# Will this change to a Trainium2 kernel pass its check?

The kernel runs 3 model parts in a row (fnetl, yuan, dsdec) on the 8 cores of one Trainium2 chip. It is written with Tile and Bass and kept as a source tree under src/, which a build step joins into one file. The check builds it, runs it in the instruction-level simulator with the race detector on, and compares the outputs with a reference. The source before the change passes.

## The change

~~~diff
--- a/src/common/constants.py
+++ b/src/common/constants.py
@@ -1,19 +1,21 @@
 import numpy as np
 from concourse import mybir
-from src.common.layout import vector
+from src.common.layout import cols
 from src.common.stream import Load
 COPY = mybir.ActivationFunctionType.Copy
 IDENT, TURN_Y, TURN_D, CAUSAL, BLOCKS = 0, 128, 256, 384, 512
 MASKED = -float(2**100)
+_ROWS = (
+    ("fnetl_g_a0", 1), ("fnetl_b_a0", 1), ("fnetl_b_m0down", 1), ("fnetl_g_b0", 1), ("fnetl_b_b0", 1), ("fnetl_g_a0", 1),
+    ("yuan_g_a", 2), ("yuan_g_m", 2), ("dsdec_g_a", 2), ("dsdec_g_m", 2),
+)
 VECTORS = {}
-_COLUMNS = (
-    ("fnetl_g_a0", 8, 8), ("fnetl_b_a0", 8, 8), ("fnetl_b_m0up", 4, 4), ("fnetl_b_m0down", 8, 8), ("fnetl_g_b0", 8, 8), ("fnetl_b_b0", 8, 8),
-    ("yuan_g_a", 16, 8), ("yuan_g_m", 16, 8), ("dsdec_g_a", 16, 8), ("dsdec_g_m", 16, 8),
-)
 _at = 0
-for _name, _blocks, _span in _COLUMNS:
-    VECTORS[_name] = (_at, _blocks, _span)
-    _at += _blocks
+for _name, _count in _ROWS:
+    VECTORS[_name] = (8 * _at, 8 * _count)
+    _at += _count
+NROWS = _at
+HIDDEN_BIAS = 8 * NROWS
 def tables():
     t = np.zeros((128, 640), np.float32)
     t[:, :128] = np.eye(128)
@@ -26,15 +28,19 @@
         t[32 * b : 32 * b + 32, BLOCKS + b] = 1.0
     return t
 def vec(kit, name, first=0, count=None):
-    at, blocks, _ = VECTORS[name]
+    at, blocks = VECTORS[name]
     return kit.arena["VECB"][:, at + first : at + first + (blocks if count is None else count)]
-def vector_loads(kit, layer):
-    return [vector(kit, name, at, span) for name, (at, _, span) in VECTORS.items() if name.startswith(layer)]
 def start_tables(kit, engine):
-    a = kit.arena
+    a, ins, at = kit.arena, kit.ins, 0
     table = kit.nc.inline_tensor(tables(), name="tables")
     kit.stream.start(Load("IDF", a["IDF"], a["IDF"][:], table[:, 0:128]))
-    kit.stream.aside(engine, [Load("TABF", a["TABF"], a["TABF"][:], table[:, 128:640]), *vector_loads(kit, "fnetl")])
+    loads = [Load("TABF", a["TABF"], a["TABF"][:], table[:, 128:640])]
+    for name, count in _ROWS:
+        loads.append(Load("VROWS", a["VROWS"], a["VROWS"][at : at + count, :], ins[name][:].rearrange("(r w) -> r w", w=1024)))
+        at += count
+    twice = ins["fnetl_b_m0up"][:].unsqueeze(0).to_broadcast([2, 512])
+    loads.append(Load("VROWS", a["VROW4"], a["VROW4"][:, :], twice))
+    kit.stream.aside(engine, loads)
 def cast_tables(kit):
     nc, dve, a, hold = kit.nc, kit.dve, kit.arena, kit.stream.hold
     hold(nc.vector, "IDF")
@@ -42,7 +48,20 @@
     nc.vector.memset(a["ONES_B"][:], 1.0)
     nc.vector.memset(a["EPS"][:], 1e-6)
     return identity
-def cast_rest(kit):
-    kit.stream.hold(kit.nc.vector, "TABF")
-    kit.dve.tick(kit.nc.vector.tensor_copy(kit.arena["CB"][:, 128:640], kit.arena["TABF"][:]))
+def turn_vectors(kit, bank):
+    nc, pe, dve, a = kit.nc, kit.pe, kit.dve, kit.arena
+    kit.stream.hold(nc.vector, "TABF")
+    dve.tick(nc.vector.tensor_copy(a["CB"][:, 128:640], a["TABF"][:]))
+    kit.stream.hold(nc.tensor, "TABF")
+    turned = a.bank(bank, HIDDEN_BIAS + 8, dtype=mybir.dt.bfloat16)
+    for k in range(8):
+        nc.tensor.transpose(turned[:, NROWS * k : NROWS * k + NROWS], a["VROWS"][:NROWS, cols(k)], a["CB"][:NROWS, :NROWS])
+    for m in range(4):
+        at = HIDDEN_BIAS + 2 * m
+        ins = nc.tensor.transpose(turned[:, at : at + 2], a["VROW4"][:, cols(m, 4, 512)], a["CB"][:2, :2])
+    pe.hold(nc.vector, pe.tick(ins))
+    vecb, rows = a["VECB"], turned[:, :HIDDEN_BIAS].rearrange("p (k r) -> p r k", r=NROWS)
+    nc.vector.tensor_copy(vecb[:, :HIDDEN_BIAS].rearrange("p (r k) -> p r k", k=8), rows)
+    pairs = turned[:, HIDDEN_BIAS:].rearrange("p (m two) -> p m two", two=2)
+    dve.tick(nc.vector.tensor_copy(vecb[:, HIDDEN_BIAS : HIDDEN_BIAS + 4], pairs[:, :, 0]))
 
--- a/src/common/fold.py
+++ b/src/common/fold.py
@@ -1,13 +1,14 @@
 from concourse import mybir
 def part_view(kit, part, blocks):
     return kit.arena[f"OUT{part}"][:].rearrange("p s (m t) -> p s m t", m=blocks)
-def receive(kit, part, bank, *, cols=320, before=None):
-    nc, a = kit.nc, kit.arena
-    got, out = a[f"IN{part}"], a.bank(bank, cols)
-    if before is not None:
-        identity = a["CB"][:, :128] if before.dtype == mybir.dt.bfloat16 else a["IDF"][:]
-        nc.tensor.matmul(out, identity, before, start=True, stop=False)
+def start(kit, bank, residual):
+    identity = kit.arena["CB"][:, :128] if residual.dtype == mybir.dt.bfloat16 else kit.arena["IDF"][:]
+    kit.nc.tensor.matmul(kit.arena.bank(bank, 320), identity, residual, start=True, stop=False)
+def receive(kit, s, part, bank):
+    nc, a, got = kit.nc, kit.arena, kit.arena[f"IN{part}"]
     for r in range(8):
-        ins = nc.tensor.matmul(out, a["CB"][:, :128], got[:, r, :], start=before is None and r == 0, stop=r == 7)
-    return kit.pe.tick(ins)
+        ins = nc.tensor.matmul(a.bank(bank, 320), a["CB"][:, :128], got[:, r, :], start=False, stop=r == 7)
+    count = kit.pe.tick(ins)
+    s.ends(kit.pe, got)
+    return count
 
--- a/src/common/kit.py
+++ b/src/common/kit.py
@@ -17,4 +17,8 @@
         self.exchange = Exchange(tc)
     def section(self, name):
         return Section(self, name)
+    def warm(self, bank, microseconds):
+        a, nc = self.arena, self.nc
+        for _ in range(round(microseconds / 0.22)):
+            nc.tensor.matmul(a.bank(bank, 512), a["ONES_B"][:], a["CB"][:, 0:512], start=True, stop=True)
 
--- a/src/common/layout.py
+++ b/src/common/layout.py
@@ -9,8 +9,8 @@
         at, step = first // 128, span // pieces
         out += [Load(key or place, a, a[:, at + i : at + i + step, :], whole[:, i : i + step, :]) for i in range(0, span, step)]
     return out
-def vector(kit, name, at, span=8):
-    src, vecb = kit.ins[name], kit.arena["VECB"]
-    blocks = src.shape[0] // 128
-    return Load(name, vecb, vecb[:, at : at + blocks].rearrange("p (h k) -> p h k", k=span), src[:].rearrange("(h p k) -> p h k", p=128, k=span))
+def zero_tail(engine, t):
+    last = t.shape[1] - 1
+    engine.memset(t[32:64, last, :], 0.0)
+    return engine.memset(t[64:128, last, :], 0.0)
 
--- a/src/common/plan.py
+++ b/src/common/plan.py
@@ -14,8 +14,9 @@
     "CB": ("K", 0, (128, 640), bf),
     "ONES_B": ("K", 1280, (128, 128), bf),
     "IDF": ("K", 1536, (128, 128), f32),
-    "VECB": ("K", 2048, (128, 108), bf),
-    "TURN3": ("K", 2272, (128, 2), bf),
+    "VECB": ("K", 2048, (128, 116), bf),
+    "TURN3": ("K", 2304, (128, 2), bf),
+    "YGA": ("K", 2336, (128, 16), f32),
     "EPS": ("K", 2528, (128, 1), f32),
     "COS2": ("K", 2560, (128, 320), bf),
     "SIN2": ("K", 3200, (128, 320), bf),
@@ -30,6 +31,8 @@
     "PT": ("C", 4160, (128, 8, 2, 80), bf),
     "XO": ("C", 6720, (128, 1024), bf),
     "TABF": ("C", 8768, (128, 512), f32),
+    "VROWS": ("C", 15168, (14, 1024), bf),
+    "VROW4": ("C", 17216, (2, 512), bf),
     "CSN": ("C", 11584, (128, 2, 3, 128), bf),
     "Y0R": ("C", 13120, (128, 1024), bf),
     "WU1": ("D", 0, (128, 8, 512), bf),
@@ -77,7 +80,6 @@
     "WU3": ("A", 21888, (128, 16, 684), bf),
     "LATT": ("B", 0, (128, 4, 3, 1024), bf),
     "ROTT": ("B", 24576, (128, 3, 1024), bf),
-    "WD3": ("C", 0, (128, 6, 2048), bf),
     "WQ3": ("D", 0, (128, 16, 384), bf),
     "WKV": ("D", 12288, (128, 16, 72), bf),
     "LAT": ("F", 0, (128, 3, 8, 512), bf),
--- a/src/dsdec/loads.py
+++ b/src/dsdec/loads.py
@@ -1,4 +1,4 @@
-from src.common import constants, layout
+from src.common import layout
 from src.common.stream import Load
 from src.dsdec.config import HID, KC, MINE, TILES
 def cache(kit):
@@ -16,7 +16,7 @@
 def latent(kit, place, name):
     return Load(place, kit.arena[place], kit.arena[place][:], kit.ins[name][:, :, :].rearrange("(p k) h e -> p k (h e)", k=KC))
 def plan(kit):
-    a, ins, out = kit.arena, kit.ins, constants.vector_loads(kit, "dsdec") + angles(kit) + cache(kit)
+    a, ins, out = kit.arena, kit.ins, angles(kit) + cache(kit)
     out += [latent(kit, "WUK", "dsdec_w_uk"), latent(kit, "WUV", "dsdec_w_uv")]
     out += layout.load(kit, "WQ3", "dsdec_w_q") + layout.load(kit, "WKV", "dsdec_w_kv")
     src = ins["dsdec_w_o"]
@@ -24,7 +24,7 @@
     gate, up = layout.load(kit, "WG3", "dsdec_w_gate", 2), layout.load(kit, "WU3", "dsdec_w_up", 2)
     for pair in zip(gate, up):
         out += pair
-    wd, src = a["WD3"], ins["dsdec_w_down"]
+    wd, src = a["WDN"], ins["dsdec_w_down"]
     out += [Load("WD3", wd, wd[:, k, :], src[128 * k : 128 * k + 128, :]) for k in range(5)]
     return out + [Load("WD3", wd, wd[: HID - 640, 5, :], src[640:HID, :])]
 
--- a/src/dsdec/stage_attend.py
+++ b/src/dsdec/stage_attend.py
@@ -87,6 +87,7 @@
         placed = dve.tick(nc.vector.tensor_copy(queries, got))
         dve.hold(nc.tensor, placed)
         counts = scores(kit)
+        kit.stream.feed(until="WD3", after=(pe, counts[0]))
         dve.hold(nc.tensor, new_token.run(kit, 5, 7, 3))
         counts.append(new_score(kit))
         done, fresh, rate = softmax(kit, counts)
--- a/src/dsdec/stage_ffn.py
+++ b/src/dsdec/stage_ffn.py
@@ -1,5 +1,5 @@
 from concourse import mybir
-from src.common.layout import cols
+from src.common.layout import cols, zero_tail
 from src.dsdec import small_norm
 from src.dsdec.config import B, FT, KD, LAST
 ACTF, MULT = mybir.ActivationFunctionType, mybir.AluOpType.mult
@@ -7,7 +7,9 @@
     nc, a, pe, act, dve = kit.nc, kit.arena, kit.pe, kit.act, kit.dve
     with kit.section("dsdec_ffn") as s:
         ident, total = a["CB"][:, :128], a.bank(0, KD * B)
-        nc.tensor.matmul(total, ident, a["GX"][:, LAST, :], start=True, stop=False)
+        pe.tick(nc.tensor.matmul(total, ident, a["GX"][:, LAST, :], start=True, stop=False))
+        s.ends(pe, a["GX"])
+        dve.tick(zero_tail(nc.vector, a["HID3"]))
         for r in range(8):
             ins = nc.tensor.matmul(total, ident, a["GO"][:, r, :], start=False, stop=r == 7)
         x4 = total.rearrange("p (m t) -> p m t", m=KD)
@@ -26,6 +28,7 @@
             if name == "WG3":
                 pe.hold(nc.scalar, pe.tick(ins))
         pe.hold(nc.vector, pe.tick(ins))
+        dve.chain()
         parts = ((slice(0, 128), slice(0, 5)), (slice(0, FT[5][1]), slice(5, 6)))
         for rows, m in parts:
             gated = act.tick(nc.scalar.activation(a["SG3"][rows, m, :], gate[rows, m, :], ACTF.Silu))
@@ -34,13 +37,11 @@
         dve.hold(nc.tensor, made)
         out = a.bank(3, KD * B).rearrange("p (m t) -> p m t", m=KD)
         for m in range(KD):
-            for k, (first, count) in enumerate(FT):
-                ins = nc.tensor.matmul(
-                    out[:, m, :], a["WD3"][:count, k, cols(m)], a["HID3"][:count, k, :], start=k == 0, stop=k == len(FT) - 1
-                )
+            for k in range(len(FT)):
+                ins = nc.tensor.matmul(out[:, m, :], a["WDN"][:, k, cols(m)], a["HID3"][:, k, :], start=k == 0, stop=k == len(FT) - 1)
         pe.hold(nc.scalar, pe.tick(ins))
         act.tick(nc.scalar.copy(a["FS"][:], out))
-        s.ends(pe, *a.get("GX", "GO", "CB", "SQ3", "ONES_B", "H3T", "WG3", "WU3", "HID3", "WD3"))
+        s.ends(pe, *a.get("GO", "CB", "SQ3", "ONES_B", "H3T", "WG3", "WU3", "HID3", "WDN"))
         s.ends(act, *a.get("SQ3", "LNR", "EPS", "SG3", "FS"))
         s.ends(dve, *a.get("X4", "HT3", "H3T", "LNR", "VECB", "SG3", "HID3"))
         s.ends_all(pe, act, dve)
--- a/src/dsdec/stage_queries.py
+++ b/src/dsdec/stage_queries.py
@@ -18,6 +18,7 @@
         for j, (first, count) in enumerate(((0, 128), (192, 128), (128, 64), (320, 64))):
             ins = contract(kit, heads[:count, j, :], a["WQ3"], first, count, h)
         pe.hold(nc.scalar, pe.tick(ins))
+        kit.stream.feed(12, after=(pe, 1))
         nc.scalar.copy(a["QB"][:, 0:2, :], heads[:, 0:2, :])
         raw = act.tick(nc.scalar.copy(a["QB"][:64, 2:4, :], heads[:64, 2:4, :]))
         down = a.bank(1, B, rows=DOWN)
--- a/src/fnetl/dft.py
+++ b/src/fnetl/dft.py
@@ -61,5 +61,7 @@
                 )
                 if last and m % 4 == 3:
                     pe.tick(ins)
+        if k == KD - 3:
+            pe.tick(ins)
     return pe.n - 1, pe.n
 
--- a/src/fnetl/loads.py
+++ b/src/fnetl/loads.py
@@ -1,4 +1,4 @@
-from src.common import constants, layout
+from src.common import layout
 from src.common.stream import Load
 from src.fnetl.config import KD, KF, KT
 def plan(kit):
--- a/src/fnetl/stage_ffn.py
+++ b/src/fnetl/stage_ffn.py
@@ -1,6 +1,6 @@
 from concourse import mybir
 from src.common import fold, norm
-from src.common.constants import vec
+from src.common.constants import HIDDEN_BIAS, vec
 from src.common.layout import cols
 from src.fnetl.config import KD, KF, ROWS
 from src.yuan.prepare import FoldHalves
@@ -24,8 +24,9 @@
         for k in range(KD):
             ins = nc.tensor.matmul(sums[:, m : m + 1], a["WU1"][:, k, hidden(m)], column[:, k : k + 1], start=k == 0, stop=k == KD - 1)
     pe.hold(nc.vector, pe.tick(ins))
-    return dve.tick(nc.vector.tensor_tensor(out, sums, vec(kit, "fnetl_b_m0up"), ALU.add)), out
-def up(kit, bias_done, bias):
+    own = a["VECB"][:, HIDDEN_BIAS : HIDDEN_BIAS + KF]
+    return dve.tick(nc.vector.tensor_tensor(out, sums, own, ALU.add)), out
+def up(kit, bias_done, bias, folds):
     nc, a, pe, act, dve = kit.nc, kit.arena, kit.pe, kit.act, kit.dve
     filled = []
     dve.hold(nc.tensor, bias_done)
@@ -45,8 +46,9 @@
                 for h in range(2):
                     ins = nc.scalar.activation(a["H1"][:, m, HALF * h : HALF * h + HALF], a.bank(2 * m + h, HALF), GELU, bias=bias[:, m : m + 1])
                 filled.append(act.tick(ins))
+                folds.steps(1)
     return filled
-def down(kit, s, filled, fold_step):
+def down(kit, s, filled, folds):
     nc, a, pe, act, dve = kit.nc, kit.arena, kit.pe, kit.act, kit.dve
     free = []
     for m in range(KD):
@@ -73,9 +75,7 @@
         if m % 4 == 3:
             s.ends(act, a[f"OUT{m // 4}"])
             s.ends(dve, a[f"OUT{m // 4}"])
-        if m < KD - 1:
-            fold_step(m)
-    fold_step(KD - 1)
+        folds.steps(2 if m % 2 else 1)
 def run(kit):
     nc, a, pe, act, dve, pool = kit.nc, kit.arena, kit.pe, kit.act, kit.dve, kit.pool
     with kit.section("fnetl_ffn") as s:
@@ -83,18 +83,18 @@
         s.ends(pool, *a.get("X1R", "CV", "STAT", "LNR"))
         bias_done, bias = hidden_bias(kit)
         nc.scalar.preload_act_table(GELU)
-        filled = up(kit, bias_done, bias)
+        kit.warm(5, BIAS_BANK - 1)
         kit.stream.feed(until="WV", after=(pe, 2))
         kit.stream.feed(24)
+        folds = FoldHalves(kit, ("WK", "WQ", "WV"))
+        folds.steps(KD)
+        filled = up(kit, bias_done, bias, folds)
         s.ends(pe, *a.get("IN0", "IN1", "WU1"))
-        for place in ("WK", "WQ"):
-            halves = FoldHalves(kit, place)
-            for k in range(KD):
-                halves.step(k)
-        down(kit, s, filled, FoldHalves(kit, "WV").step)
+        down(kit, s, filled, folds)
         nc.scalar.preload_act_table_set(norm.TABLES)
-        s.ends(pe, *a.get("H1", "WD1", "VECB"))
-        s.ends(act, *a.get("H1", "STAT"))
+        folds.steps(3 * KD)
+        s.ends(pe, *a.get("H1", "WD1", "VECB", "ONES_B", "CB"))
+        s.ends(act, *a.get("H1", "STAT", "WK", "WQ", "WV", "FOLD", "YGA"))
         s.ends(dve, *a.get("STAT", "VECB", "WK", "WQ", "WV", "FOLD"))
         s.ends_all(pe, act, dve)
 
--- a/src/fnetl/stage_norm.py
+++ b/src/fnetl/stage_norm.py
@@ -8,7 +8,10 @@
     nc, a, pe, act, dve = kit.nc, kit.arena, kit.pe, kit.act, kit.dve
     with kit.section("fnetl_norm") as s:
         residual = [a["X1R"][:, 4 * h : 4 * h + 4, :].rearrange("p m t -> p (m t)") for h in range(2)]
-        full = [fold.receive(kit, part, part, before=residual[part]) for part in range(2)]
+        for part in range(2):
+            fold.start(kit, part, residual[part])
+        kit.warm(5, 3)
+        full = [fold.receive(kit, s, part, part) for part in range(2)]
         sums = [a.bank(6, 80), a.bank(7, 80)]
         count, rate = norm.centered(kit, full, [a.bank(0, 320), a.bank(1, 320)], sums, vec(kit, "fnetl_g_b0"))
         act.hold(nc.vector, count)
@@ -29,7 +32,7 @@
             ins = nc.tensor.transpose(rows[:, 128 * m : 128 * m + 128], a["Y0T"][:, m, :], a["CB"][:, :128])
         pe.hold(nc.scalar, pe.tick(ins))
         act.tick(nc.scalar.copy(a["Y0R"][:ROWS, :].rearrange("r (p m) -> r m p", m=KD), rows.rearrange("r (m p) -> r m p", m=KD)))
-        s.ends(pe, *a.get("CB", "IDF", "X1R", "IN0", "IN1", "VB", "SQ", "SQ2", "ONES_B", "Y0T"))
+        s.ends(pe, *a.get("CB", "IDF", "X1R", "VB", "SQ", "SQ2", "ONES_B", "Y0T"))
         s.ends(act, *a.get("VB", "VS", "CV", "SQ", "LNR", "Y0T", "Y0R", "EPS", "SQ2"))
         s.ends(dve, *a.get("VB", "VS", "CV", "LNR", "Y0T", "VECB"))
         s.ends_all(pe, act, dve)
--- a/src/fnetl/stage_rows.py
+++ b/src/fnetl/stage_rows.py
@@ -1,17 +1,23 @@
 from concourse import mybir
 from src.common import constants, norm
 from src.common.constants import vec
+from src.common.layout import zero_tail
 from src.fnetl import dft
 MULT = mybir.AluOpType.mult
 def run(kit):
     nc, a, pe, act, dve = kit.nc, kit.arena, kit.pe, kit.act, kit.dve
     with kit.section("fnetl_rows") as s:
         constants.start_tables(kit, nc.scalar)
-        kit.stream.feed(until="WD1")
+        kit.stream.feed(until="SD6")
         nc.scalar.preload_act_table_set(norm.TABLES)
         identity = constants.cast_tables(kit)
-        full = dft.own_sums(kit, identity, lambda: constants.cast_rest(kit))
-        kit.stream.hold(nc.vector, "fnetl_g_a0")
+        kit.pool.tick(zero_tail(nc.gpsimd, a["WDN"]))
+        s.ends(kit.pool, a["WDN"])
+        full = dft.own_sums(kit, identity, lambda: constants.turn_vectors(kit, 0))
+        dve.chain()
+        dve.tick(nc.vector.tensor_copy(a["YGA"][:], vec(kit, "yuan_g_a")))
+        kit.stream.feed(until="WD1", after=(pe, full[0] - 1))
+        kit.stream.feed(until="WK")
         banks = [a.bank(b, 320) for b in dft.V_BANKS]
         dve.chain()
         count, rate = norm.centered(kit, full, banks, [a.bank(6, 80), a.bank(7, 80)], vec(kit, "fnetl_g_a0"))
@@ -21,8 +27,8 @@
             out = a[f"X1B{h}"]
             dve.tick(nc.vector.tensor_tensor(out[:], a["CV"][:, 4 * h : 4 * h + 4, :], norm.over(rate, 4), MULT))
             s.ends(dve, out)
-        s.ends(pe, *a.get("CB", "CT", "CTT", "X", "XO", "CD", "SD", "PT", "VB", "SQ", "ONES_B"))
+        s.ends(pe, *a.get("CB", "CT", "CTT", "X", "XO", "CD", "SD", "PT", "VROWS", "VROW4", "VB", "SQ", "ONES_B"))
         s.ends(act, *a.get("PT", "VB", "VS", "CV", "SQ", "LNR", "EPS"))
-        s.ends(dve, *a.get("IDF", "CB", "TABF", "VECB", "ONES_B", "EPS", "CTT", "PT", "VB", "VS", "CV", "LNR"))
+        s.ends(dve, *a.get("IDF", "CB", "TABF", "VECB", "YGA", "ONES_B", "EPS", "CTT", "PT", "VB", "VS", "CV", "LNR"))
         s.ends_all(pe, act, dve)
 
--- a/src/schedule.py
+++ b/src/schedule.py
@@ -59,16 +59,14 @@
     exchange.gather((flat(a["Y1X"]), a["GX"][:]))
     m3s_key_rows(kit)
     stage_cache.turn_sequence(kit, 1)
-    send_rows(kit, a["Y1R"], kit.outs[1], 40, 2048)
     stage_queries.run(kit)
     exchange.scatter((a["QS"][:], a["GQ"][:]))
     stage_cache.turn_sequence(kit, 2)
-    with kit.section("dsdec_weights"):
-        kit.stream.feed(until="WD3")
     stage_attend.run(kit)
     exchange.scatter((a["CS"][:], a["GC"][:]))
     stage_out.run(kit)
     exchange.gather((flat(a["OS"]), a["GO"][:]))
+    send_rows(kit, a["Y1R"], kit.outs[1], 40, 2048)
     dsdec_ffn.run(kit)
     exchange.gather((flat(a["FS"]), a["GF"][:]))
     dsdec_finish.run(kit)
--- a/src/yuan/loads.py
+++ b/src/yuan/loads.py
@@ -1,4 +1,4 @@
-from src.common import constants, layout
+from src.common import layout
 from src.common.stream import Load
 from src.yuan.config import HID
 def angles(kit):
@@ -10,7 +10,7 @@
             out.append(Load("CSN", csn, csn[:80, c, 2, half], src[240:320, :]))
     return out
 def plan(kit):
-    out = constants.vector_loads(kit, "yuan_g_a")
+    out = []
     for place, name in (("WK", "yuan_w_k"), ("WQ", "yuan_w_q"), ("WV", "yuan_w_v")):
         out += layout.load(kit, place, name)
     out += angles(kit)
@@ -19,7 +19,6 @@
     gate, up = layout.load(kit, "WG", "yuan_w_gate", 2), layout.load(kit, "WU", "yuan_w_up", 2)
     for pair in zip(gate, up):
         out += pair
-    out += constants.vector_loads(kit, "yuan_g_m")
     wd, src = kit.arena["WDN"], kit.ins["yuan_w_down"]
     out += [Load("WDN", wd, wd[:, k, :], src[128 * k : 128 * k + 128, :]) for k in range(5)]
     return out + [Load("WDN", wd, wd[: HID - 640, 5, :], src[640:HID, :])]
--- a/src/yuan/prepare.py
+++ b/src/yuan/prepare.py
@@ -4,15 +4,21 @@
 ALU = mybir.AluOpType
 RING = 4
 class FoldHalves:
-    def __init__(self, kit, place):
-        self.kit, self.w = kit, kit.arena[place]
-        kit.stream.hold(kit.nc.vector, place, "yuan_g_a")
-    def step(self, k):
-        kit, nc, w = self.kit, self.kit.nc, self.w
-        gain, high = vec(kit, "yuan_g_a"), kit.arena["FOLD"][:, k % RING, :]
-        kit.dve.tick(nc.vector.tensor_scalar_mul(high, w[:, k + KZ, :], gain[:, k + KZ : k + KZ + 1]))
-        kit.dve.chain()
-        kit.dve.tick(nc.vector.scalar_tensor_tensor(w[:, k, :], w[:, k, :], gain[:, k : k + 1], high, ALU.mult, ALU.add))
+    def __init__(self, kit, places):
+        self.kit, self.todo, self.added = kit, [(place, k) for place in places for k in range(KZ)], []
+    def steps(self, count):
+        kit, nc = self.kit, self.kit.nc
+        for _ in range(min(count, len(self.todo))):
+            (place, k), n = self.todo.pop(0), len(self.added)
+            w, high = kit.arena[place], kit.arena["FOLD"][:, n % RING, :]
+            if k == 0:
+                kit.stream.hold(nc.scalar, place)
+            if n >= RING:
+                kit.dve.hold(nc.scalar, self.added[n - RING])
+            scale = kit.arena["YGA"][:, k + KZ : k + KZ + 1]
+            kit.act.hold(nc.vector, kit.act.tick(nc.scalar.mul(high, w[:, k + KZ, :], scale)))
+            gain = vec(kit, "yuan_g_a")[:, k : k + 1]
+            self.added.append(kit.dve.tick(nc.vector.scalar_tensor_tensor(w[:, k, :], w[:, k, :], gain, high, ALU.mult, ALU.add)))
 def turn_angles(kit, bank):
     nc, a, pe, dve = kit.nc, kit.arena, kit.pe, kit.dve
     with kit.section("yuan_angles") as s:
--- a/src/yuan/stage_attention.py
+++ b/src/yuan/stage_attention.py
@@ -5,6 +5,7 @@
 def run(kit):
     nc, a, pe, act, dve = kit.nc, kit.arena, kit.pe, kit.act, kit.dve
     with kit.section("yuan_attention") as s:
+        kit.warm(5, 7)
         turned, v_done = project.run(kit)
         kit.stream.feed(40, after=(pe, 2))
         s.ends(pe, *a.get("GZ", "GZC", "WK", "WQ", "WV"))
--- a/src/yuan/stage_ffn.py
+++ b/src/yuan/stage_ffn.py
@@ -1,14 +1,17 @@
 from concourse import mybir
 from src.common import evacuate, norm
-from src.common.layout import cols
+from src.common.layout import cols, zero_tail
 from src.yuan.config import FT, KD, ROWS, T
 SILU, MULT = mybir.ActivationFunctionType.Silu, mybir.AluOpType.mult
 BANKS = ((0, 1), (2, 3), (4, 5), (6, 7))
 def run(kit):
-    nc, a, pe, act, dve = kit.nc, kit.arena, kit.pe, kit.act, kit.dve
+    nc, a, pe, act, dve, pool = kit.nc, kit.arena, kit.pe, kit.act, kit.dve, kit.pool
     with kit.section("yuan_ffn") as s:
         parts = [a[f"IN{part}"][:].rearrange("p r (k t) -> p r k t", k=KD // 2) for part in range(2)]
         made = []
+        pool.tick(zero_tail(nc.gpsimd, a["HID"]))
+        s.ends(pool, a["HID"])
+        kit.warm(5, 7)
         def products(m, part):
             first, count = FT[m]
             for k in range(KD // 2):
@@ -31,23 +34,23 @@
                 dve.hold(nc.scalar, made[m - 2])
             gated = a["SG"][:count, m % 2, :]
             n = act.tick(nc.scalar.activation(gated, a.bank(BANKS[m % 4][0], T, rows=count), SILU))
+            if m == len(FT) - 1:
+                pool.hold(nc.vector)
             act.hold(nc.vector, n)
             made.append(dve.tick(nc.vector.tensor_tensor(a["HID"][:count, m, :], gated, a.bank(BANKS[m % 4][1], T, rows=count), MULT)))
         s.ends(pe, *a.get("IN0", "IN1", "WG", "WU"))
         kit.stream.feed(21, after=(pe, full))
         nc.scalar.preload_act_table_set(norm.TABLES)
         def product(m, out):
-            for k, (first, count) in enumerate(FT):
+            for k in range(len(FT)):
                 if m == 0:
                     dve.hold(nc.tensor, made[k])
-                ins = nc.tensor.matmul(
-                    out, a["WDN"][:count, k, cols(m)], a["HID"][:count, k, :], start=k == 0, stop=k == len(FT) - 1
-                )
+                ins = nc.tensor.matmul(out, a["WDN"][:, k, cols(m)], a["HID"][:, k, :], start=k == 0, stop=k == len(FT) - 1)
             return ins
         dve.hold(nc.tensor, made[2])
         kit.stream.hold(nc.tensor, "WDN")
         evacuate.by_receiver(kit, s, KD, (4, 5, 6, 7, 0, 1, 2, 3), product, per_part=8, tokens=ROWS)
-        s.ends(pe, *a.get("HID", "WDN"))
+        s.ends(pe, *a.get("HID", "WDN", "ONES_B", "CB"))
         s.ends(act, a["SG"])
         s.ends(dve, *a.get("SG", "HID"))
         s.ends_all(pe, act, dve)
--- a/src/yuan/stage_finish.py
+++ b/src/yuan/stage_finish.py
@@ -5,8 +5,10 @@
     nc, a, pe, act, dve = kit.nc, kit.arena, kit.pe, kit.act, kit.dve
     with kit.section("yuan_finish") as s:
         for part in range(2):
+            fold.start(kit, part, a["X2"][:, KZ * part : KZ * part + KZ, :].rearrange("p m t -> p (m t)"))
+        for part in range(2):
             m = slice(KZ * part, KZ * part + KZ)
-            full = fold.receive(kit, part, part, before=a["X2"][:, m, :].rearrange("p m t -> p (m t)"))
+            full = fold.receive(kit, s, part, part)
             line, engine = (act, nc.scalar) if part else (dve, nc.vector)
             copy = nc.scalar.copy if part else nc.vector.tensor_copy
             pe.hold(engine, full)
@@ -20,7 +22,7 @@
             pe.hold(nc.scalar, pe.tick(ins))
             out = a["Y1R"][:ROWS, 1024 * part : 1024 * part + 1024].rearrange("r (p m) -> r m p", m=KZ)
             act.tick(nc.scalar.copy(out, rows.rearrange("r (m p) -> r m p", m=KZ)))
-        s.ends(pe, *a.get("IN0", "IN1", "X2", "Y1T", "CB", "IDF"))
+        s.ends(pe, *a.get("X2", "Y1T", "CB", "IDF"))
         s.ends(act, *a.get("Y1T", "Y1X", "Y1R"))
         s.ends(dve, *a.get("Y1T", "Y1X"))
         s.ends_all(pe, act, dve)
--- a/src/yuan/stage_norm.py
+++ b/src/yuan/stage_norm.py
@@ -9,9 +9,12 @@
     with kit.section("yuan_norm") as s:
         z, total = z_rows(kit), a.bank(2, ROWS)
         for part in range(2):
+            fold.start(kit, part, z)
+        kit.warm(5, 4)
+        for part in range(2):
             m = slice(KZ * part, KZ * part + KZ)
             bank = a.bank(part, 320).rearrange("p (m t) -> p m t", m=KZ)
-            full = fold.receive(kit, part, part, before=z)
+            full = fold.receive(kit, s, part, part)
             pe.hold(nc.scalar, full)
             squared = act.tick(nc.scalar.activation(a["SQ2"][:, m, :], bank, ACTF.Square))
             act.hold(nc.vector, squared)
@@ -30,7 +33,7 @@
             m, out = slice(KZ * part, KZ * part + KZ), a[f"H2T{part}"]
             dve.tick(nc.vector.tensor_tensor(out[:], a["HT"][:, m, :], norm.over(rate, KZ), ALU.mult))
             s.ends(dve, out)
-        s.ends(pe, *a.get("IN0", "IN1", "Y0T", "SQ2", "ONES_B", "CB"))
+        s.ends(pe, *a.get("Y0T", "SQ2", "ONES_B", "CB"))
         s.ends(act, *a.get("SQ2", "LNR", "EPS"))
         s.ends(dve, *a.get("X2", "HT", "LNR", "VECB"))
         s.ends_all(pe, act, dve)
~~~

## Review

The change rewrites vector loading, folding and tile placement. Which files make up src, and how large is the tree that has to be followed?

~~~text
$ wc -l src/*
    1 src/NAME
  206 src/build.py
   31 src/common/arena.py
   47 src/common/constants.py
   19 src/common/evacuate.py
   15 src/common/exchange.py
   12 src/common/fold.py
   19 src/common/kit.py
   15 src/common/layout.py
   13 src/common/lines.py
   45 src/common/norm.py
  119 src/common/plan.py
   23 src/common/section.py
   50 src/common/stream.py
   24 src/dsdec/config.py
   29 src/dsdec/loads.py
   27 src/dsdec/new_token.py
   14 src/dsdec/small_norm.py
  107 src/dsdec/stage_attend.py
   50 src/dsdec/stage_cache.py
   46 src/dsdec/stage_ffn.py
   25 src/dsdec/stage_finish.py
   26 src/dsdec/stage_out.py
   45 src/dsdec/stage_queries.py
   13 src/fnetl/config.py
   64 src/fnetl/dft.py
   13 src/fnetl/loads.py
   99 src/fnetl/stage_ffn.py
   35 src/fnetl/stage_norm.py
   27 src/fnetl/stage_rows.py
    5 src/main.py
   80 src/schedule.py
   71 src/yuan/attend.py
   19 src/yuan/config.py
   20 src/yuan/enter.py
   25 src/yuan/loads.py
   29 src/yuan/prepare.py
   59 src/yuan/project.py
   22 src/yuan/stage_attention.py
   53 src/yuan/stage_ffn.py
   26 src/yuan/stage_finish.py
   36 src/yuan/stage_norm.py
 1704 total
~~~

The listing showed 1704 lines, with the memory map in src/common/plan.py at 119 lines. Which offsets and sizes do VECB, TURN3, EPS, WDN and HID have, and which tiles share their bytes?

~~~text
$ cat -n src/common/plan.py | sed -n '1,80p'
1	from concourse import mybir
2	bf, f32 = mybir.dt.bfloat16, mybir.dt.float32
3	REGIONS = {
4	    "K": 7168,
5	    "A": 44032,
6	    "B": 32768,
7	    "C": 24576,
8	    "D": 16384,
9	    "F": 27648,
10	    "H": 14336,
11	    "E": 45056,
12	}
13	PLACES = {
14	    "CB": ("K", 0, (128, 640), bf),
15	    "ONES_B": ("K", 1280, (128, 128), bf),
16	    "IDF": ("K", 1536, (128, 128), f32),
17	    "VECB": ("K", 2048, (128, 108), bf),
18	    "TURN3": ("K", 2272, (128, 2), bf),
19	    "EPS": ("K", 2528, (128, 1), f32),
20	    "COS2": ("K", 2560, (128, 320), bf),
21	    "SIN2": ("K", 3200, (128, 320), bf),
22	    "M3": ("K", 3840, (128, 128), bf),
23	    "STAT": ("K", 4096, (128, 64), f32),
24	    "LNR": ("K", 4352, (128, 160), f32),
25	    "X": ("A", 0, (128, 5, 1024), bf),
26	    "CD": ("A", 10240, (128, 8, 1024), bf),
27	    "SD": ("A", 26624, (128, 8, 1024), bf),
28	    "CT": ("C", 0, (128, 2, 640), bf),
29	    "CTT": ("C", 2560, (128, 5, 160), bf),
30	    "PT": ("C", 4160, (128, 8, 2, 80), bf),
31	    "XO": ("C", 6720, (128, 1024), bf),
32	    "TABF": ("C", 8768, (128, 512), f32),
33	    "CSN": ("C", 11584, (128, 2, 3, 128), bf),
34	    "Y0R": ("C", 13120, (128, 1024), bf),
35	    "WU1": ("D", 0, (128, 8, 512), bf),
36	    "WD1": ("D", 8192, (128, 4, 1024), bf),
37	    "OUT0": ("E", 0, (128, 8, 320), bf),
38	    "OUT1": ("E", 5120, (128, 8, 320), bf),
39	    "IN0": ("E", 10240, (128, 8, 320), bf),
40	    "IN1": ("E", 15360, (128, 8, 320), bf),
41	    "VS": ("E", 20480, (128, 8, 80), f32),
42	    "VB": ("E", 37120, (128, 8, 80), bf),
43	    "CV": ("E", 23040, (128, 8, 80), f32),
44	    "SQ": ("E", 25600, (128, 8, 80), bf),
45	    "X1B0": ("E", 26880, (128, 4, 80), bf),
46	    "X1B1": ("E", 27520, (128, 4, 80), bf),
47	    "X1R": ("E", 28160, (128, 8, 80), f32),
48	    "H1": ("E", 30720, (128, 4, 640), bf),
49	    "FOLD": ("H", 0, (128, 4, 256), bf),
50	    "Y0T": ("E", 35840, (128, 8, 80), bf),
51	    "WG": ("A", 0, (128, 16, 688), bf),
52	    "WU": ("A", 22016, (128, 16, 688), bf),
53	    "WQ": ("B", 0, (128, 16, 256), bf),
54	    "WK": ("B", 8192, (128, 16, 256), bf),
55	    "WV": ("B", 16384, (128, 16, 256), bf),
56	    "WO": ("B", 24576, (128, 2, 2048), bf),
57	    "WDN": ("C", 0, (128, 6, 2048), bf),
58	    "GZ": ("E", 10240, (128, 8, 320), bf),
59	    "GZC": ("E", 15360, (128, 8, 320), bf),
60	    "ZN": ("E", 20480, (128, 8, 40), bf),
61	    "AB": ("E", 21120, (128, 2, 2, 320), bf),
62	    "H2T0": ("E", 21120, (128, 8, 40), bf),
63	    "H2T1": ("E", 21760, (128, 8, 40), bf),
64	    "QK": ("E", 23680, (128, 4, 320), bf),
65	    "Y1T": ("E", 23680, (128, 16, 40), bf),
66	    "V": ("E", 26240, (128, 3, 256), bf),
67	    "P": ("E", 27776, (128, 2, 3, 320), bf),
68	    "HID": ("E", 27776, (128, 6, 320), bf),
69	    "Y1R": ("E", 27776, (128, 2048), bf),
70	    "PTT": ("E", 31616, (128, 2, 3, 320), bf),
71	    "SG": ("E", 31872, (128, 2, 320), f32),
72	    "MIX": ("E", 37120, (128, 2, 320), bf),
73	    "X2": ("E", 38400, (128, 16, 40), f32),
74	    "HT": ("E", 40960, (128, 16, 40), f32),
75	    "SQ2": ("E", 43520, (128, 16, 40), bf),
76	    "WG3": ("A", 0, (128, 16, 684), bf),
77	    "WU3": ("A", 21888, (128, 16, 684), bf),
78	    "LATT": ("B", 0, (128, 4, 3, 1024), bf),
79	    "ROTT": ("B", 24576, (128, 3, 1024), bf),
80	    "WD3": ("C", 0, (128, 6, 2048), bf),
~~~

The change calls s.ends early on several tiles. What does src/common/section.py do on ends and ends_all?

~~~text
$ cat -n src/common/section.py | sed -n '1,23p'
1	class Section:
2	    def __init__(self, kit, name):
3	        self.kit, self.done = kit, {}
4	        self.guard = kit.tc.tile_critical(name=name, done=self.done)
5	    def __enter__(self):
6	        for line in self.kit.lines:
7	            line.n = 0
8	        self.kit.arena.touched.clear()
9	        self.kit.stream.enter(self)
10	        self.guard.__enter__()
11	        return self
12	    def ends(self, line, *tensors):
13	        self.at(line.sem, line.n, tensors)
14	    def ends_all(self, *lines):
15	        for line in lines:
16	            self.ends(line, *(self.kit.arena.banks[i] for i in sorted(self.kit.arena.touched)))
17	    def at(self, sem, value, tensors):
18	        self.done.setdefault((sem, value), []).extend(t[:] for t in tensors)
19	    def __exit__(self, *exc):
20	        for line in self.kit.lines:
21	            if line.n:
22	                self.at(line.sem, line.n, ())
23	        return self.guard.__exit__(*exc)
~~~

The map puts WDN over C 0 to 24576, with VROWS free to start at 15168. Which keys and counts does src/fnetl/dft.py use, and which loads must be started before?

~~~text
$ cat -n src/fnetl/dft.py | sed -n '1,64p'
1	from concourse import mybir
2	from src.common.layout import cols
3	from src.fnetl.config import KD, KT, ROWS
4	BANK_OF = {m: (1 + m // 3, 160 * (m % 3)) for m in range(KD)}
5	V_BANKS = (4, 5)
6	def own_sums(kit, identity, meanwhile):
7	    nc, a, pe, act, dve, hold = kit.nc, kit.arena, kit.pe, kit.act, kit.dve, kit.stream.hold
8	    ident, ctt, pt = a["CB"], a["CTT"], a["PT"]
9	    dve.hold(nc.tensor, identity)
10	    hold(nc.tensor, "CT0", "CT1")
11	    turned = a.bank(0, 800, dtype=mybir.dt.bfloat16)
12	    for i in range(KT):
13	        for c in range(2):
14	            at = 80 * (2 * i + c)
15	            ins = nc.tensor.transpose(turned[:, at : at + 80], a["CT"][:80, c, 128 * i : 128 * i + 128], ident[:80, :80])
16	    pe.hold(nc.vector, pe.tick(ins))
17	    ct_ready = dve.tick(nc.vector.tensor_copy(ctt[:].rearrange("p i t -> p (i t)"), turned))
18	    dve.hold(nc.tensor, ct_ready)
19	    full = {}
20	    for i in range(KT):
21	        hold(nc.tensor, f"X{i}")
22	        for m in range(KD):
23	            bank, at = BANK_OF[m]
24	            ins = nc.tensor.matmul(
25	                a.bank(bank, 160, at=at), a["X"][:, i, cols(m)], ctt[:, i, :],
26	                start=i == 0 and m % 3 == 0, stop=i == KT - 1, skip_group_check=True,
27	            )
28	            if i == KT - 1 and (m % 3 == 2 or m == KD - 1):
29	                full[bank] = pe.tick(ins)
30	    ready = {}
31	    for bank, count in full.items():
32	        line, engine = (act, nc.scalar) if bank % 2 else (dve, nc.vector)
33	        first, blocks = 3 * (bank - 1), min(3, KD - 3 * (bank - 1))
34	        both = a.bank(bank, 160 * blocks).rearrange("p (m c t) -> p m c t", m=blocks, c=2)
35	        pe.hold(engine, count)
36	        if line is act:
37	            nc.scalar.copy(pt[:, first : first + blocks, 0, :], both[:, :, 0, :])
38	            ins = nc.scalar.mul(pt[:, first : first + blocks, 1, :], both[:, :, 1, :], -1.0)
39	        else:
40	            nc.vector.tensor_copy(pt[:, first : first + blocks, 0, :], both[:, :, 0, :])
41	            ins = nc.vector.tensor_scalar_mul(pt[:, first : first + blocks, 1, :], both[:, :, 1, :], -1.0)
42	        ready[bank] = (line, line.tick(ins))
43	    meanwhile()
44	    def value(m):
45	        return a.bank(V_BANKS[m // 4], ROWS, at=ROWS * (m % 4))
46	    for m in range(KD):
47	        nc.tensor.matmul(
48	            value(m), a["XO"][:80, cols(m)], ident[:80, :80], start=m % 4 == 0, stop=False, skip_group_check=True
49	        )
50	    for k in range(KD):
51	        if k % 3 == 0:
52	            line, count = ready[BANK_OF[k][0]]
53	            line.hold(nc.tensor, count)
54	        for c, place in enumerate(("CD", "SD")):
55	            if k % 2 == 0:
56	                hold(nc.tensor, f"{place}{k}")
57	            last = k == KD - 1 and c == 1
58	            for m in range(KD):
59	                ins = nc.tensor.matmul(
60	                    value(m), a[place][:, k, cols(m)], pt[:, k, c, :], start=False, stop=last, skip_group_check=True
61	                )
62	                if last and m % 4 == 3:
63	                    pe.tick(ins)
64	    return pe.n - 1, pe.n
~~~

The transposed vectors must give the old column order. Which elements does cols pick in src/common/layout.py, and how does vector place them?

~~~text
$ cat -n src/common/layout.py | sed -n '1,15p'
1	from src.common.stream import Load
2	def cols(block, span=8, size=1024):
3	    first = size * (block // span)
4	    return slice(first + block % span, first + size, span)
5	def load(kit, place, name, pieces=1, *, span=8, key=None):
6	    a, src, out = kit.arena[place], kit.ins[name], []
7	    for first in range(0, src.shape[0], 128 * span):
8	        whole = src[first : first + 128 * span, :].rearrange("(p k) f -> p k f", k=span)
9	        at, step = first // 128, span // pieces
10	        out += [Load(key or place, a, a[:, at + i : at + i + step, :], whole[:, i : i + step, :]) for i in range(0, span, step)]
11	    return out
12	def vector(kit, name, at, span=8):
13	    src, vecb = kit.ins[name], kit.arena["VECB"]
14	    blocks = src.shape[0] // 128
15	    return Load(name, vecb, vecb[:, at : at + blocks].rearrange("p (h k) -> p h k", k=span), src[:].rearrange("(h p k) -> p h k", p=128, k=span))
~~~

The fold steps now run across ACT and DVE within this stage. What order of engine waits, banks and ticks does src/fnetl/stage_ffn.py hold?

~~~text
$ cat -n src/fnetl/stage_ffn.py | sed -n '1,80p'
1	from concourse import mybir
2	from src.common import fold, norm
3	from src.common.constants import vec
4	from src.common.layout import cols
5	from src.fnetl.config import KD, KF, ROWS
6	from src.yuan.prepare import FoldHalves
7	GELU, ALU = mybir.ActivationFunctionType.Gelu_apprx_tanh, mybir.AluOpType
8	HALF = 4 * ROWS
9	BIAS_BANK = 7
10	def hidden(m):
11	    return cols(m, KF, 128 * KF)
12	def residual(kit):
13	    nc, a, dve, pool = kit.nc, kit.arena, kit.dve, kit.pool
14	    both = a["STAT"][:, 0:KD]
15	    dve.hold(nc.gpsimd, dve.tick(nc.vector.tensor_tensor(both, vec(kit, "fnetl_b_a0"), vec(kit, "fnetl_b_m0down"), ALU.add)))
16	    rate = norm.over(a["LNR"][:, 80 : 80 + ROWS], KD)
17	    pool.tick(nc.gpsimd.tensor_tensor(a["X1R"][:], a["CV"][:], rate, ALU.mult))
18	    pool.chain()
19	    pool.tick(nc.gpsimd.tensor_tensor(a["X1R"][:], a["X1R"][:], norm.along(both, ROWS), ALU.add))
20	def hidden_bias(kit):
21	    nc, a, pe, dve = kit.nc, kit.arena, kit.pe, kit.dve
22	    column, out, sums = vec(kit, "fnetl_b_a0"), a["STAT"][:, KD : KD + KF], a.bank(BIAS_BANK, KF)
23	    for m in range(KF):
24	        for k in range(KD):
25	            ins = nc.tensor.matmul(sums[:, m : m + 1], a["WU1"][:, k, hidden(m)], column[:, k : k + 1], start=k == 0, stop=k == KD - 1)
26	    pe.hold(nc.vector, pe.tick(ins))
27	    return dve.tick(nc.vector.tensor_tensor(out, sums, vec(kit, "fnetl_b_m0up"), ALU.add)), out
28	def up(kit, bias_done, bias):
29	    nc, a, pe, act, dve = kit.nc, kit.arena, kit.pe, kit.act, kit.dve
30	    filled = []
31	    dve.hold(nc.tensor, bias_done)
32	    for part in range(2):
33	        got = a[f"IN{part}"][:].rearrange("p r (k t) -> p r k t", k=4)
34	        for m in range(KF):
35	            for k in range(4):
36	                for h in range(2):
37	                    ins = nc.tensor.matmul(
38	                        a.bank(2 * m + h, HALF), a["WU1"][:, 4 * part + k, hidden(m)], got[:, 4 * h : 4 * h + 4, k, :],
39	                        start=part == 0 and k == 0, stop=part == 1 and k == 3,
40	                    )
41	            if part == 0 and m == 0:
42	                pe.tick(ins)
43	            if part == 1:
44	                pe.hold(nc.scalar, pe.tick(ins))
45	                for h in range(2):
46	                    ins = nc.scalar.activation(a["H1"][:, m, HALF * h : HALF * h + HALF], a.bank(2 * m + h, HALF), GELU, bias=bias[:, m : m + 1])
47	                filled.append(act.tick(ins))
48	    return filled
49	def down(kit, s, filled, fold_step):
50	    nc, a, pe, act, dve = kit.nc, kit.arena, kit.pe, kit.act, kit.dve
51	    free = []
52	    for m in range(KD):
53	        banks = (2 * m % 8, 2 * m % 8 + 1)
54	        if m >= 4:
55	            act.hold(nc.tensor, free[m - 4][0])
56	            dve.hold(nc.tensor, free[m - 4][1])
57	        for k in range(KF):
58	            if m == 0:
59	                act.hold(nc.tensor, filled[k])
60	            for h, bank in enumerate(banks):
61	                ins = nc.tensor.matmul(
62	                    a.bank(bank, HALF), a["WD1"][:, k, cols(m)], a["H1"][:, k, HALF * h : HALF * h + HALF],
63	                    start=k == 0, stop=k == KF - 1,
64	                )
65	        full = pe.tick(ins)
66	        out = fold.part_view(kit, m // 4, 4)
67	        rows = [a.bank(bank, HALF).rearrange("p (s t) -> p s t", s=4) for bank in banks]
68	        pe.hold(nc.scalar, full)
69	        one = act.tick(nc.scalar.copy(out[:, 0:4, m % 4, :], rows[0]))
70	        pe.hold(nc.vector, full)
71	        two = dve.tick(nc.vector.tensor_copy(out[:, 4:8, m % 4, :], rows[1]))
72	        free.append((one, two))
73	        if m % 4 == 3:
74	            s.ends(act, a[f"OUT{m // 4}"])
75	            s.ends(dve, a[f"OUT{m // 4}"])
76	        if m < KD - 1:
77	            fold_step(m)
78	    fold_step(KD - 1)
79	def run(kit):
80	    nc, a, pe, act, dve, pool = kit.nc, kit.arena, kit.pe, kit.act, kit.dve, kit.pool
~~~

Sections declare when tensors are done through tile_critical. Where in the docs is tile_critical with done described?

~~~text
$ grep -rnE tile_critical docs
(library or docs, not printed)
~~~

dft.py showed no hold on a load beyond SD6, and KD-3 gives the tick before the two last ones; cols matches the (p k) order. The pages on tile_critical are at 02-tile.md 118. How are done lists with overlapping tiles treated?

~~~text
$ cat -n docs/trainium-docs/programming-models/02-tile.md | sed -n '80,159p'
(library or docs, not printed)
~~~

The added zero_tail on HID and the warm on bank 5 meet the products here. Which banks and orders does src/yuan/stage_ffn.py use?

~~~text
$ cat -n src/yuan/stage_ffn.py | sed -n '1,53p'
1	from concourse import mybir
2	from src.common import evacuate, norm
3	from src.common.layout import cols
4	from src.yuan.config import FT, KD, ROWS, T
5	SILU, MULT = mybir.ActivationFunctionType.Silu, mybir.AluOpType.mult
6	BANKS = ((0, 1), (2, 3), (4, 5), (6, 7))
7	def run(kit):
8	    nc, a, pe, act, dve = kit.nc, kit.arena, kit.pe, kit.act, kit.dve
9	    with kit.section("yuan_ffn") as s:
10	        parts = [a[f"IN{part}"][:].rearrange("p r (k t) -> p r k t", k=KD // 2) for part in range(2)]
11	        made = []
12	        def products(m, part):
13	            first, count = FT[m]
14	            for k in range(KD // 2):
15	                for bank, name in zip(BANKS[m % 4], ("WG", "WU")):
16	                    ins = nc.tensor.matmul(
17	                        a.bank(bank, T, rows=count), a[name][:, KD // 2 * part + k, first : first + count], parts[part][:, :, k, :],
18	                        start=part == 0 and k == 0, stop=part == 1 and k == KD // 2 - 1,
19	                    )
20	            return ins
21	        for m in range(4):
22	            ins = products(m, 0)
23	        kit.stream.feed(until="WO3", after=(pe, pe.tick(ins)))
24	        for m, (first, count) in enumerate(FT):
25	            if m >= 4:
26	                dve.hold(nc.tensor, made[m - 4])
27	                products(m, 0)
28	            full = pe.tick(products(m, 1))
29	            pe.hold(nc.scalar, full)
30	            if m >= 2:
31	                dve.hold(nc.scalar, made[m - 2])
32	            gated = a["SG"][:count, m % 2, :]
33	            n = act.tick(nc.scalar.activation(gated, a.bank(BANKS[m % 4][0], T, rows=count), SILU))
34	            act.hold(nc.vector, n)
35	            made.append(dve.tick(nc.vector.tensor_tensor(a["HID"][:count, m, :], gated, a.bank(BANKS[m % 4][1], T, rows=count), MULT)))
36	        s.ends(pe, *a.get("IN0", "IN1", "WG", "WU"))
37	        kit.stream.feed(21, after=(pe, full))
38	        nc.scalar.preload_act_table_set(norm.TABLES)
39	        def product(m, out):
40	            for k, (first, count) in enumerate(FT):
41	                if m == 0:
42	                    dve.hold(nc.tensor, made[k])
43	                ins = nc.tensor.matmul(
44	                    out, a["WDN"][:count, k, cols(m)], a["HID"][:count, k, :], start=k == 0, stop=k == len(FT) - 1
45	                )
46	            return ins
47	        dve.hold(nc.tensor, made[2])
48	        kit.stream.hold(nc.tensor, "WDN")
49	        evacuate.by_receiver(kit, s, KD, (4, 5, 6, 7, 0, 1, 2, 3), product, per_part=8, tokens=ROWS)
50	        s.ends(pe, *a.get("HID", "WDN"))
51	        s.ends(act, a["SG"])
52	        s.ends(dve, *a.get("SG", "HID"))
53	        s.ends_all(pe, act, dve)
~~~

The page says a tile listed under several keys counts as finished once all of them are reached, and that Tile orders aliases at section edges if alloc_sbuf_tensor_at put them on common bytes under different names. What does the page say from line 160 on about a left-out tensor placed by hand?

~~~text
$ cat -n docs/trainium-docs/programming-models/02-tile.md | sed -n '160,200p'
(library or docs, not printed)
~~~

02-tile.md line 160 says a left-out tensor placed by hand keeps the drains with a warning. The attention stage gains only a warm. Does src/yuan/stage_attention.py list ONES_B and CB for PE at its end, and what else does it list?

~~~text
$ cat -n src/yuan/stage_attention.py | sed -n '1,22p'
1	from src.common import evacuate
2	from src.common.layout import cols
3	from src.yuan import attend, project
4	from src.yuan.config import KD, ROWS
5	def run(kit):
6	    nc, a, pe, act, dve = kit.nc, kit.arena, kit.pe, kit.act, kit.dve
7	    with kit.section("yuan_attention") as s:
8	        turned, v_done = project.run(kit)
9	        kit.stream.feed(40, after=(pe, 2))
10	        s.ends(pe, *a.get("GZ", "GZC", "WK", "WQ", "WV"))
11	        s.ends(kit.pool, *a.get("GZ", "GZC"))
12	        mixed = attend.run(kit, turned, v_done)
13	        act.hold(nc.tensor, mixed[-1])
14	        def product(m, out):
15	            for h in range(2):
16	                ins = nc.tensor.matmul(out, a["WO"][:, h, cols(m)], a["MIX"][:, h, :], start=h == 0, stop=h == 1)
17	            return ins
18	        evacuate.by_receiver(kit, s, KD, (0, 1, 2, 3, 5, 6), product, per_part=8, tokens=ROWS)
19	        s.ends(pe, *a.get("AB", "QK", "V", "P", "PTT", "MIX", "WO", "CB"))
20	        s.ends(act, *a.get("QK", "V", "P", "PTT", "MIX", "STAT"))
21	        s.ends(dve, *a.get("AB", "COS2", "SIN2", "V", "P", "PTT", "STAT"))
22	        s.ends_all(pe, act, dve)
~~~

stage_attention.py lines 19 to 22 list no ONES_B, which the added warm reads. Does ONES_B appear in any other attention file, and which end lists over src name it?

~~~text
$ grep -rnE 'ONES_B|self\.lines|warn' src
src/common/norm.py:11:        ins = kit.nc.tensor.matmul(total, kit.arena["ONES_B"][:], src[:, m, :], start=first and m == 0, stop=last and m == blocks - 1)
src/common/kit.py:14:        self.lines = (self.pe, self.act, self.dve, self.pool)
src/common/constants.py:42:    nc.vector.memset(a["ONES_B"][:], 1.0)
src/common/plan.py:15:    "ONES_B": ("K", 1280, (128, 128), bf),
src/fnetl/stage_rows.py:24:        s.ends(pe, *a.get("CB", "CT", "CTT", "X", "XO", "CD", "SD", "PT", "VB", "SQ", "ONES_B"))
src/fnetl/stage_rows.py:26:        s.ends(dve, *a.get("IDF", "CB", "TABF", "VECB", "ONES_B", "EPS", "CTT", "PT", "VB", "VS", "CV", "LNR"))
src/fnetl/stage_norm.py:32:        s.ends(pe, *a.get("CB", "IDF", "X1R", "IN0", "IN1", "VB", "SQ", "SQ2", "ONES_B", "Y0T"))
src/dsdec/stage_ffn.py:43:        s.ends(pe, *a.get("GX", "GO", "CB", "SQ3", "ONES_B", "H3T", "WG3", "WU3", "HID3", "WD3"))
src/dsdec/stage_queries.py:42:        s.ends(pe, *a.get("SQ3", "ONES_B", "H3T", "WQ3", "WKV", "WUKT", "QB", "M3"))
src/yuan/stage_norm.py:33:        s.ends(pe, *a.get("IN0", "IN1", "Y0T", "SQ2", "ONES_B", "CB"))
~~~

No end list under src/yuan/stage_attention.py names ONES_B. The library's handling of a left-out tensor rests on 02-tile.md line 160, which describes kept drains with a warning. Does the changed kernel pass, with ONES_B unlisted in yuan_attention and the width of yuan's last hidden tile unread?

## Verdict

1. Placement: VECB ends at K 2048+232=2280, before TURN3 at 2304; YGA ends at 2336+64=2400, before EPS at 2528. VROWS is C 15168 to 17216 and VROW4 ends at 18240. The WDN tail starts at 5*4096=20480, so its memset misses them.
2. Vectors: cols in layout.py lines 3 and 4 picks p*8+k, the old order. Bank 0 is free after ct_ready (dft.py line 18).
3. Early feed: dft.py holds stop at SD6. The new tick at k=5 is full[0]-1.
4. Folding: ACT and DVE now hand FOLD slots over with waits in one program order. PE reaches tick 2 without ACT, so the WQ load cannot deadlock. Steps are 8+4+12=24.
5. Tails: HID's memset precedes the last DVE product through pool.hold; HID3's through chain. Stale finite WDN rows meet zero rows. Yuan's width was not read, so this part is likely.
6. Warm writes bank 5 on PE before PE's own later matmuls there (src/fnetl/stage_ffn.py line 38).
7. Early ends follow the last reads of IN0, IN1 and GX. The moved Y1R send and WDN load are likely ordered by Tile at section edges.
8. Heaviest and open: yuan_attention reads ONES_B without listing it. The page says drains with a warning, which likely costs only time.

Forecast: passes.

## The check

~~~text
tile_stack_fnetl_yuan_dsdec.py: 40 modules, 1591 lines
Relative error of output 0 in the simulator: 2.732e-03
Relative error of output 1 in the simulator: 6.245e-03
Relative error of output 2 in the simulator: 6.803e-03
1 passed
~~~

## What the pass rests on

The check passed, with output errors of 2.732e-03, 6.245e-03 and 6.803e-03. Among the new guards, the FOLD ring wait alone stands between an ACT overwrite and a DVE read in the first eight steps. Does the race detector report FOLD when that wait is removed?

In src/yuan/prepare.py the wait kit.dve.hold(nc.scalar, self.added[n - RING]) keeps ACT from writing a FOLD slot before DVE has read it four steps earlier. RING is 4, and fnetl_ffn calls folds.steps(KD) with KD 8, so the fifth to eighth multiplications reuse slots 0 to 3 without any other wait of ACT on DVE between them. Without the wait ACT can overwrite the slot that the DVE scalar_tensor_tensor still reads, so the race detector should report a write on FOLD unordered with that read.

~~~diff
--- a/src/yuan/prepare.py
+++ b/src/yuan/prepare.py
@@ -13,8 +13,6 @@
             w, high = kit.arena[place], kit.arena["FOLD"][:, n % RING, :]
             if k == 0:
                 kit.stream.hold(nc.scalar, place)
-            if n >= RING:
-                kit.dve.hold(nc.scalar, self.added[n - RING])
             scale = kit.arena["YGA"][:, k + KZ : k + KZ + 1]
             kit.act.hold(nc.vector, kit.act.tick(nc.scalar.mul(high, w[:, k + KZ, :], scale)))
             gain = vec(kit, "yuan_g_a")[:, k : k + 1]
~~~

Data race: the detector likely raises RaceCondition in fnetl_ffn on FOLD, between the ACT multiplication that writes a reused slot and the DVE addition that reads it.

~~~text
tile_stack_fnetl_yuan_dsdec.py: 40 modules, 1589 lines
E   concourse.bass_interp.WorkerRaceCondition: Worker process crashed during simulation: 1 (exit code 1), 2 (exit code 1), 3 (exit code 1), 4 (exit code 1), 5 (exit code 1), 6 (exit code 1), 7 (exit code 1), 8 (exit code 1)
E   Worker 1 raised bass_rust.RaceCondition: Single-core race (core 0)
E   WRITE(timed_kernel/FOLD_616) without proper synchronization with prior op READ(timed_kernel/FOLD_616) which is DVE instruction #22, but this WRITE is only synchronized with DVE instructions through #19.
E   Prior Instruction I-619 : DVE TensorScalarPtr wait:S[stream_4]>=48 out=[dt.bfloat16@timed_kernel/WK_100_set:[[4096, 128], [1, 256]]] in=[dt.bfloat16@timed_kernel/WK_100_set:[[4096, 128], [1, 256]], dt.bfloat16@timed_kernel/VECB_262_set+48:[[116, 128], [1, 1]], dt.bfloat16@timed_kernel/FOLD_616_set:[[1024, 128], [1, 256]]] op0=AluOpType.mult reverse0=False op1=AluOpType.add reverse1=False apply_transpose=False is_tensor_scalar_addr=False is_scalar_tensor_tensor=True is_tensor_tensor_scan=False negate_second_output=False  update:S[line_dve]++1 layer=timed_kernel
E   Current Instruction I-629 : ACT Activation out=[dt.bfloat16@timed_kernel/FOLD_616_set:[[1024, 128], [1, 256]]] in=[dt.bfloat16@timed_kernel/WK_100_set+3072:[[4096, 128], [1, 256]], 0, dt.float32@timed_kernel/YGA_413_set+12:[[16, 128], [1, 1]], 0] func=ActivationFunctionType.Identity  update:S[line_act]++1 layer=timed_kernel
E   Prior READ AP: PhysicalAccessPattern(ap=[[1024, 128], [1, 256]], offset=0, dtype=dt.bfloat16, dynamic_ap_info=None, memref='timed_kernel/FOLD_616', memsetref='timed_kernel/FOLD_616_set', shape_register=None, bass_ap=None)
E   Current WRITE AP: PhysicalAccessPattern(ap=[[1024, 128], [1, 256]], offset=0, dtype=dt.bfloat16, dynamic_ap_info=None, memref='timed_kernel/FOLD_616', memsetref='timed_kernel/FOLD_616_set', shape_register=None, bass_ap=None)
E   Shadow view of prior READ:417
E   Shadow view of current WRITE:417
E   Prior Instruction Traceback:
E     File "test_sim_stack_fnetl_yuan_dsdec.py", line 1161, in test_tile_stack_fnetl_yuan_dsdec
E       _rtest()
E     File "test_sim_stack_fnetl_yuan_dsdec.py", line 867, in test_tile_stack_fnetl_yuan_dsdec
E       _ret = tile_stack_fnetl_yuan_dsdec_kernel(tc, ins, outs)
E     File "src/main.py:5, in tile_stack_fnetl_yuan_dsdec_kernel
E       schedule__run(tc, ins, outs)
E     File "src/schedule.py:23, in schedule__run
E       schedule__fnetl(kit)
E     File "src/schedule.py:41, in schedule__fnetl
E       fnetl_stage_ffn__run(kit)
E     File "src/fnetl/stage_ffn.py:90, in fnetl_stage_ffn__run
E       folds.steps(fnetl_config__KD)
E     File "src/yuan/prepare.py:19, in steps
E       self.added.append(kit.dve.tick(nc.vector.scalar_tensor_tensor(w[:, k, :], w[:, k, :], gain, high, yuan_prepare__ALU.mult, yuan_prepare__ALU.add)))
E   Current Instruction Traceback:
E     File "test_sim_stack_fnetl_yuan_dsdec.py", line 1161, in test_tile_stack_fnetl_yuan_dsdec
E       _rtest()
E     File "test_sim_stack_fnetl_yuan_dsdec.py", line 867, in test_tile_stack_fnetl_yuan_dsdec
E       _ret = tile_stack_fnetl_yuan_dsdec_kernel(tc, ins, outs)
E     File "src/main.py:5, in tile_stack_fnetl_yuan_dsdec_kernel
E       schedule__run(tc, ins, outs)
E     File "src/schedule.py:23, in schedule__run
E       schedule__fnetl(kit)
E     File "src/schedule.py:41, in schedule__fnetl
E       fnetl_stage_ffn__run(kit)
E     File "src/fnetl/stage_ffn.py:90, in fnetl_stage_ffn__run
E       folds.steps(fnetl_config__KD)
E     File "src/yuan/prepare.py:17, in steps
E       kit.act.hold(nc.vector, kit.act.tick(nc.scalar.mul(high, w[:, k + yuan_config__KZ, :], scale)))
E   caused by RuntimeError: in instruction I-629: OpDebugInfo(OpDebugInfoData { op_name: None, tensorizer_id: None, filename: Some("tile_stack_fnetl_yuan_dsdec.py"), lineno: Some(886), bass_funcname: Some("yuan_prepare__FoldHalves.steps"), kernel_name: Some("test_tile_stack_fnetl_yuan_dsdec:timed_kernel"), 
E   (The other workers' errors are in this exception's `raised`, and on stderr.)
1 failed
~~~

## Why

The changed kernel passed. In src/yuan/prepare.py, each step has ACT multiply one block of WK, WQ or WV into one of four FOLD slots, and DVE adds from that slot after waiting for ACT's tick. From the fifth step ACT also waits on line_dve for the addition four steps earlier. Without that wait, the detector raised RaceCondition in fnetl_ffn: ACT's write for k=4 was synchronized with DVE only through #19, while the read for k=0 was #22. This isolates the slot-reuse wait; no run isolates the vector transposes, the zero tails, the early ends or the unlisted ONES_B in yuan_attention. Across these versions, FOLD held where a slot's rewrite came behind a wait that covers its last read, and failed where ACT rewrote it without one.

Read before the verdict: src/common/plan.py:1-80, src/common/section.py:1-23, src/fnetl/dft.py:1-64, src/common/layout.py:1-15, src/fnetl/stage_ffn.py:1-80, docs/trainium-docs/programming-models/02-tile.md:80-159, src/yuan/stage_ffn.py:1-53, docs/trainium-docs/programming-models/02-tile.md:160-200, src/yuan/stage_attention.py:1-22.
